# Will this change to a Trainium2 kernel pass its check?

The kernel runs 3 model parts in a row (pythia, gemma, granited) on the 8 cores of one Trainium2 chip. It is written with Tile and Bass and kept as a source tree under src/, which a build step joins into one file. The check builds it, runs it in the instruction-level simulator with the race detector on, and compares the outputs with a reference. The source before the change passes.

## The change

~~~diff
--- a/src/common/arena.py
+++ b/src/common/arena.py
@@ -9,7 +9,9 @@
 G = HA + 20 * KB
 RECV = G + 18 * KB
 RING = RECV + 10 * KB
-RING_END = 191 * KB
+G2 = 173 * KB
+RING_END = G2
+END = G2 + 18 * KB
 class Arena:
     def __init__(self, tc, stack):
         self.sbuf = stack.enter_context(tc.sbuf_pool(name="arena", bufs=1))
--- a/src/common/exchange.py
+++ b/src/common/exchange.py
@@ -1,32 +1,28 @@
-from src.common import arena
-from src.common.env import BF16, GROUPS, P
-def gather(env, out, src, pattern, stream=None, **sizes):
-    with env.tc.collective(replica_groups=GROUPS, shared_outs=[out], sems=1, stream=stream) as cc:
-        (recv,) = cc.sems
-        inc = cc.remote_dma_broadcast_einops(out, src, remote_sem=recv, repeat=pattern, sizes=sizes)
-        cc.wait_inc(recv, inc, acquire=[out])
-def scatter(env, out, src, pattern, stream=None, **sizes):
-    with env.tc.collective(replica_groups=GROUPS, shared_outs=[out], sems=1, stream=stream) as cc:
-        (recv,) = cc.sems
-        inc = cc.remote_dma_broadcast_einops(out, src, remote_sem=recv, rearrange=pattern, sizes=sizes)
-        cc.wait_inc(recv, inc, acquire=[out])
-def to_owners(env, part, stream):
-    recv = env.arena.sb("recv", list(part.shape), BF16, arena.RECV)
-    scatter(env, recv[:], part[:], "R (S p) a c -> S (R p) a c", stream)
-    return recv
+from src.common.env import GROUPS
 class Round:
-    def __init__(self, env, stream, outs):
-        self.env, self.outs, self.turn = env, outs, 0
-        self.opened = env.tc.collective(replica_groups=GROUPS, shared_outs=[o[:] for o in outs], sems=len(outs), stream=stream)
-    def __enter__(self):
+    def __init__(self, env, stream, outs, count):
+        self.turn, self.sent = 0, {}
+        self.opened = env.tc.collective(replica_groups=GROUPS, shared_outs=[o[:] for o in outs], sems=count, stream=stream)
         self.cc = self.opened.__enter__()
-        return self
-    def __exit__(self, *what):
-        return self.opened.__exit__(*what)
-    def gather(self, src, pattern):
-        out, sem = self.outs[self.turn], self.cc.sems[self.turn]
+    def close(self):
+        self.opened.__exit__(None, None, None)
+    def _send(self, out, src, **how):
+        sem = self.cc.sems[self.turn]
+        inc = self.cc.remote_dma_broadcast_einops(out, src, remote_sem=sem, **how)
+        self.sent[self.turn] = (sem, inc, out)
         self.turn += 1
-        inc = self.cc.remote_dma_broadcast_einops(out[:], src, remote_sem=sem, repeat=pattern)
-        self.cc.wait_inc(sem, inc, acquire=[out[:]])
-        return out
+        return self.turn - 1
+    def gather(self, out, src, pattern):
+        return self._send(out, src, repeat=pattern)
+    def scatter(self, out, src, pattern):
+        return self._send(out, src, rearrange=pattern)
+    def arrive(self, turn, block=False):
+        sem, inc, out = self.sent.pop(turn)
+        self.cc.wait_inc(sem, inc, acquire=[out], block_collective=block)
+def gather(env, out, src, pattern, stream):
+    one = Round(env, stream, [out], 1)
+    one.arrive(one.gather(out, src, pattern))
+    one.close()
+def to_owners(ex, recv, part):
+    ex.arrive(ex.scatter(recv[:], part[:], "R (S p) a c -> S (R p) a c"))
 
--- a/src/common/order.py
+++ b/src/common/order.py
@@ -5,11 +5,9 @@
     for gen in gens:
         for _ in gen:
             pass
-def weave(main, *fills, after=None):
+def weave(main, *fills):
     for n, _ in enumerate(main):
         for gen, at, every in fills:
             if n >= at and (n - at) % every == 0:
                 step(gen)
-        if after:
-            after(n)
 
--- a/src/common/owner.py
+++ b/src/common/owner.py
@@ -6,6 +6,7 @@
 BF_AT = [at + 2560 for at in KEEP_AT]
 SQ_AT, T_AT, H_AT, R_AT = (arena.X + 7680 + n for n in (0, 1280, 3840, 5120))
 ROWS_AT = [arena.X + 13312, arena.X + 18432]
+LAST_ROWS_AT = [arena.RECV, arena.RECV + 5120]
 def sum_tokens(env, recv):
     tiles = recv.shape[2] // P
     pieces = []
@@ -13,7 +14,7 @@
         ps = env.state["att"].next("own_sum", [P, n, TOKENS])
         for j in range(n):
             for a in range(2):
-                env.stream.mark = env.nc.tensor.matmul(ps[:, j, 16 * a : 16 * a + 16], lhsT=recv[:, a, P * (lo + j) : P * (lo + j + 1)], rhs=env.consts.token[:], start=True, stop=True)
+                env.nc.tensor.matmul(ps[:, j, 16 * a : 16 * a + 16], lhsT=recv[:, a, P * (lo + j) : P * (lo + j + 1)], rhs=env.consts.token[:], start=True, stop=True)
         pieces.append((ps, lo, n))
     return pieces
 def squares(env, pieces, tiles):
@@ -33,9 +34,9 @@
     return r.unsqueeze(1).to_broadcast([P, n, TOKENS])
 def over_tokens(cols, n):
     return cols.unsqueeze(2).to_broadcast([P, n, TOKENS])
-def rows(env, half, y):
+def rows(env, y, at):
     tiles = y.shape[1]
-    out = env.arena.sb("own_rows", [TOKENS, tiles, P], BF16, ROWS_AT[half])
+    out = env.arena.sb("own_rows", [TOKENS, tiles, P], BF16, at)
     for lo in range(0, tiles, 8):
         n = min(8, tiles - lo)
         ps = env.state["tp"].next("own_rows_t", [TOKENS, n, P], BF16)
@@ -44,8 +45,8 @@
         env.nc.vector.tensor_copy(out=out[:, lo : lo + n, :], in_=ps[:])
         yield
     return out
-def publish(env, half, y, dest):
-    mine = yield from rows(env, half, y)
+def publish(env, half, y, dest, at):
+    mine = yield from rows(env, y, at)
     width = y.shape[1] * P
     every = env.nc.dram_tensor(f"all_{dest.name}{half}", [CORES, TOKENS, width], BF16)
     exchange.gather(env, every[:, :, :], mine[:].rearrange("t k p -> t (k p)"), "R t c -> S R t c", "out")
--- a/src/common/stream.py
+++ b/src/common/stream.py
@@ -1,8 +1,6 @@
 from dataclasses import dataclass
-from concourse import mybir
 from src.common import arena
 from src.common.env import BF16, P
-SYNC = mybir.DependencyInfo(mybir.DependencyClass.Sync, mybir.DependencyReason.DATA)
 @dataclass
 class Load:
     name: str
@@ -11,7 +9,7 @@
     width: int
     pieces: object
     inner: int = 1
-    cut: int = 0
+    run: int = 0
 class Weight:
     def __init__(self, load):
         self.load, self.pages = load, []
@@ -24,14 +22,11 @@
         self.env = env
         self.free = [(arena.RING, arena.RING_END)]
         self.queue, self.held = [], {}
-        self.paced = False
-        self.mark = None
     def add(self, loads):
         for load in loads:
             self.held[load.name] = Weight(load)
             self.queue += [(load, lo) for lo in range(0, load.rows, load.per)]
-        if not self.paced:
-            self.pump()
+        self.pump()
     def give(self, base, end):
         merged = []
         for a, b in sorted(self.free + [(base, end)]):
@@ -40,10 +35,8 @@
             else:
                 merged.append((a, b))
         self.free = merged
-    def tick(self, pages=1):
-        self.pump(pages, self.mark)
-    def pump(self, pages=None, after=None):
-        while self.queue and pages != 0:
+    def pump(self):
+        while self.queue:
             load, lo = self.queue[0]
             hi = min(load.rows, lo + load.per)
             shape = [P, hi - lo, load.width]
@@ -52,17 +45,13 @@
             if at is None:
                 return
             self.queue.pop(0)
-            pages = pages and pages - 1
             self.free = [(a + size if a == at else a, b) for a, b in self.free if (a, b) != (at, at + size)]
             tile = self.env.arena.sb(f"w_{load.name}_{lo}", shape, BF16, at)
             self.held[load.name].pages.append((tile, at, size))
-            step = load.cut or hi - lo
-            for k in range(lo, hi, step):
-                for part, src in load.pieces(tile[:, k - lo : min(hi, k + step) - lo], k, min(hi, k + step)):
-                    dma = self.env.nc.sync.dma_start(out=part, in_=src)
-                    if after:
-                        self.env.tc.add_manual_dep(dma.ins, after.ins.name, SYNC, reason="pace")
-                        after = None
+            for part, src in load.pieces(tile[:], lo, hi):
+                run = load.run or part.shape[-1]
+                for n in range(0, part.shape[-1], run):
+                    self.env.nc.sync.dma_start(out=part[..., n : min(n + run, part.shape[-1])], in_=src[..., n : min(n + run, part.shape[-1])])
     def get(self, name):
         w = self.held[name]
         assert len(w.pages) == -(-w.load.rows // w.load.per), (name, len(w.pages), self.queue[:1], self.free)
@@ -71,8 +60,7 @@
         for name in names:
             for _, at, size in self.held.pop(name).pages:
                 self.give(at, at + size)
-        if not self.paced:
-            self.pump()
+        self.pump()
 def rows_of(src):
     return lambda t, lo, hi: [(t, src[:, lo:hi])]
 
--- a/src/gemma/config.py
+++ b/src/gemma/config.py
@@ -1,9 +1,9 @@
-from src.common.arena import G, HA, NT, X
+from src.common.arena import G2, HA, NT, X
 T, D, HD, FF = 512, 2304, 256, 1152
 KT = D // 128
 EPS = 1e-6
 SCALE, CAP = 0.0625, 50.0
-HT_AT = [G, G + 9216]
+RUN = 256
 QKT_AT = HA
 V_AT = HA + 4096
 MIXT_AT = HA + 6144
@@ -14,7 +14,7 @@
 HID_AT = HA
 GELU_AT = [HA + 18432, HA + 19456]
 ROT_RAW_AT = [X + 20 * 1024, X + 21 * 1024]
-PART_AT = [NT, NT + 10240]
+PART_AT = {"gm_part": [NT, NT + 10240], "gm_down": [G2, G2 + 9216]}
 EIGHT = ("core_a", "core_b", "hbm")
 SHARD = {
     "gemma_w_q": (None, EIGHT),
--- a/src/gemma/mlp.py
+++ b/src/gemma/mlp.py
@@ -4,22 +4,22 @@
 CHUNK = 384
 TILES = CHUNK // P
 def o_loads(env):
-    return [Load("gemma_o", 2, 1, c.D, rows_of(env.ins["gemma_w_o"].rearrange("(k p) n -> p k n", p=P)))]
+    return [Load("gemma_o", 2, 1, c.D, rows_of(env.ins["gemma_w_o"].rearrange("(k p) n -> p k n", p=P)), run=c.RUN)]
 def mlp_loads(env):
     def cols(name, s, k, n):
         src = env.ins[name][:, s * n : (s + 1) * n].rearrange("(k p) n -> p k n", p=P)
-        return Load(f"{name}{s}", k, k // 3, n, rows_of(src))
+        return Load(f"{name}{s}", k, k // 3, n, rows_of(src), run=c.RUN if n > CHUNK else 0)
     pairs = [cols(name, s, c.KT, CHUNK) for s in range(c.FF // CHUNK) for name in ("gemma_w_gate", "gemma_w_up")]
     return pairs + [cols("gemma_w_down", s, c.FF // P, 2 * CHUNK) for s in range(c.D // CHUNK // 2)]
 def rows_out(env, half, name, kt, lhs, rhs, done=lambda s: None):
     nc, st = env.nc, env.state
-    part = st["gm"][f"part{half}"] = env.arena.sb(f"{name}{half}", [P, 2, c.D], BF16, c.PART_AT[half])
+    part = st["gm"][f"part{half}"] = env.arena.sb(f"{name}{half}", [P, 2, c.D], BF16, c.PART_AT[name][half])
     for s in range(c.D // CHUNK):
         for a in range(2):
             toks = slice(P * (2 * half + a), P * (2 * half + a) + P)
             acc = st["acc"].next(name, [P, CHUNK])
             for k in range(kt):
-                env.stream.mark = nc.tensor.matmul(acc[:], lhsT=lhs(k, toks), rhs=rhs(k, s), start=k == 0, stop=k == kt - 1)
+                nc.tensor.matmul(acc[:], lhsT=lhs(k, toks), rhs=rhs(k, s), start=k == 0, stop=k == kt - 1)
             copy = nc.scalar.copy if a else nc.vector.tensor_copy
             copy(out=part[:, a, s * CHUNK : (s + 1) * CHUNK], in_=acc[:])
             if a and half:
@@ -42,7 +42,7 @@
         for j, name in enumerate(names):
             w = env.stream.get(name)
             for k in range(c.KT):
-                env.stream.mark = nc.tensor.matmul(acc[:, j], lhsT=w.at(k, slice(m * P, m * P + P)), rhs=toks[:, k], start=k == 0, stop=k == c.KT - 1)
+                nc.tensor.matmul(acc[:, j], lhsT=w.at(k, slice(m * P, m * P + P)), rhs=toks[:, k], start=k == 0, stop=k == c.KT - 1)
             if j == 0:
                 yield
         g = a.sb("gm_gelu", [P, 256], BF16, c.GELU_AT[m % 2])
--- a/src/gemma/owner.py
+++ b/src/gemma/owner.py
@@ -1,7 +1,14 @@
-from src.common import exchange, owner
+from src.common import arena, exchange, owner
 from src.common.env import ALU, BF16, CORES, F32, P
 from src.gemma import config as c
-def spread(env, half, x, gain):
+def open_round(env, name, width, at, stream):
+    gm = env.state["gm"]
+    recv = env.state["recv"] = env.arena.sb("recv", [P, 2, width], BF16, arena.RECV)
+    gm[name] = [env.arena.sb(f"{name}{half}", [P, CORES, c.KT, owner.TOKENS], BF16, at + 9216 * half) for half in range(2)]
+    env.state["ex"] = exchange.Round(env, stream, [recv, *gm[name]], 4)
+def arrive(env, block=False):
+    env.state["ex"].arrive(env.state["gm"].pop("sent"), block)
+def spread(env, x, gain, into):
     nc, a, gm = env.nc, env.arena, env.state["gm"]
     sq = owner.squares(env, [(x, 0, c.KT)], c.KT)
     yield
@@ -10,14 +17,12 @@
     nc.vector.tensor_tensor(out=t[:], in0=x, in1=owner.over_tiles(r, c.KT), op=ALU.mult)
     h = a.sb("own_h", [P, c.KT, owner.TOKENS], BF16, owner.H_AT)
     nc.vector.tensor_tensor(out=h[:], in0=t[:], in1=owner.over_tokens(gm[gain], c.KT), op=ALU.mult)
-    every = a.sb(f"h_t{half}", [P, CORES, c.KT, owner.TOKENS], BF16, c.HT_AT[half])
-    exchange.gather(env, every[:], h[:], "R f k t -> S f R k t", half)
-    return every
+    gm["sent"] = env.state["ex"].gather(into[:], h[:], "R f k t -> S f R k t")
 def add_normed(env, half, x, gain, out):
     nc, gm = env.nc, env.state["gm"]
-    recv = exchange.to_owners(env, gm[f"part{half}"], half)
+    exchange.to_owners(env.state["ex"], env.state["recv"], gm[f"part{half}"])
     yield
-    pieces = owner.sum_tokens(env, recv)
+    pieces = owner.sum_tokens(env, env.state["recv"])
     sq = owner.squares(env, pieces, c.KT)
     yield
     r = owner.token_rstd(env, sq, c.EPS)
@@ -27,13 +32,12 @@
     nc.vector.tensor_tensor(out=t[:], in0=t[:], in1=owner.over_tokens(gm[gain], c.KT), op=ALU.mult)
     nc.vector.tensor_tensor(out=out, in0=x, in1=t[:], op=ALU.add)
 def enter(env, half):
-    gm = env.state["gm"]
-    gm.setdefault("h", {})[half] = yield from spread(env, half, env.state[f"y0{half}"][:, 0 : c.KT], "g_a")
+    yield from spread(env, env.state[f"y0{half}"][:, 0 : c.KT], "g_a", env.state["gm"]["h"][half])
 def middle(env, half):
     gm = env.state["gm"]
     x2 = gm[f"x2{half}"] = env.arena.sb(f"x2{half}", [P, c.KT, owner.TOKENS], F32, owner.KEEP_AT[half])
     yield from add_normed(env, half, env.state[f"y0{half}"][:, 0 : c.KT], "g_a2", x2[:])
-    gm.setdefault("h2", {})[half] = yield from spread(env, half, x2[:], "g_m")
+    yield from spread(env, x2[:], "g_m", gm["h2"][half])
 def leave(env, half):
     y = env.state[f"y1{half}"] = env.arena.sb(f"y1{half}", [P, c.KT, owner.TOKENS], BF16, owner.BF_AT[half])
     yield from add_normed(env, half, env.state["gm"][f"x2{half}"][:], "g_m2", y[:])
--- a/src/gemma/qkv.py
+++ b/src/gemma/qkv.py
@@ -14,7 +14,7 @@
     acc = env.state["acc"].next("gm_qkv", [P, 2, 256])
     for m in range(2):
         for k in range(c.KT):
-            env.stream.mark = nc.tensor.matmul(acc[:, m], lhsT=w.at(k, slice(m * P, m * P + P)), rhs=toks[:, k], start=k == 0, stop=k == c.KT - 1)
+            nc.tensor.matmul(acc[:, m], lhsT=w.at(k, slice(m * P, m * P + P)), rhs=toks[:, k], start=k == 0, stop=k == c.KT - 1)
         yield acc
     if half == 1:
         env.stream.done(name)
--- a/src/granited/config.py
+++ b/src/granited/config.py
@@ -1,15 +1,16 @@
-from src.common.arena import G, HA, NT
+from src.common.arena import G2, HA, NT, X
 LAYERS, B, D, HEADS, HD, PAST, FF = 3, 32, 2048, 4, 64, 256, 512
 KT = D // 128
 OWN = KT // 8
 EPS = 1e-5
 SCALE = 0.125
 RESIDUAL = 0.5
-CUT = 2048
-ENTRY_AT = NT
-ROUND_AT = [NT + 4096, NT + 11264]
-KT_AT = [G, G + 8192]
-SMALL_AT, SMALL_END = HA + 9216, HA + 20480
+RUN = 256
+ENTRY_AT = NT + 16384
+ROUND_AT = [G2, G2 + 7168]
+KT_AT = [HA + 9216, HA]
+X0_AT = HA + 17408
+SMALL_AT, SMALL_END = X + 13312, X + 23552
 EIGHT = ("core_a", "core_b", "hbm")
 SHARD = {
     "granited_w_q": (None, None, EIGHT),
--- a/src/granited/layers.py
+++ b/src/granited/layers.py
@@ -10,17 +10,18 @@
             fill()
             order.step(keys, turns)
         between(layer)
-        with residual.open_round(env, layer) as ex:
-            key, value = attention.queries(env, layer, feats)
-            mix = attention.run(env, layer, key, value)
-            residual.add(env, mlp.attention_out(env, layer, ex, mix, wait), c.RESIDUAL)
-            feats = residual.share(env, ex, (layer, "g_m"))
-            wait(2)
-            residual.add(env, mlp.run(env, layer, ex, feats, lambda: wait(2)), c.RESIDUAL / 2)
-            if layer < last:
-                feats = residual.share(env, ex, (layer + 1, "g_a"))
-                wait()
-            order.finish(keys)
-            if layer == last:
-                residual.store(env, ex)
+        ex = residual.open_round(env, layer)
+        key, value = attention.queries(env, layer, feats)
+        mix = attention.run(env, layer, key, value)
+        residual.add(env, mlp.attention_out(env, layer, ex, mix, wait), c.RESIDUAL)
+        feats = residual.share(env, ex, (layer, "g_m"))
+        wait(2)
+        residual.add(env, mlp.run(env, layer, ex, feats, lambda: wait(2)), c.RESIDUAL / 2)
+        if layer < last:
+            feats = residual.share(env, ex, (layer + 1, "g_a"))
+            wait()
+        order.finish(keys)
+        if layer == last:
+            residual.store(env, ex)
+        ex.close()
 
--- a/src/granited/mlp.py
+++ b/src/granited/mlp.py
@@ -8,10 +8,10 @@
     tiles = CORES * n
     for m in range(c.OWN):
         for k in range(tiles):
-            env.stream.mark = nc.tensor.matmul(acc[:, m, :], lhsT=w.at(k, slice(m * P, m * P + P)), rhs=every[:, k // n, k % n, :], start=k == 0, stop=k == tiles - 1)
+            nc.tensor.matmul(acc[:, m, :], lhsT=w.at(k, slice(m * P, m * P + P)), rhs=every[:, k // n, k % n, :], start=k == 0, stop=k == tiles - 1)
     return acc
 def attention_out(env, layer, ex, mix, fill):
-    every = ex.gather(mix[:], "R f k t -> S f R k t")
+    every = ex.share(mix, "R f k t -> S f R k t")
     fill()
     acc = own_columns(env, "gr_o", weights.get(env, layer, "w_o"), every)
     weights.done(env, layer, "w_o")
@@ -37,7 +37,7 @@
     nc.vector.tensor_tensor(out=u[:], in0=u[:], in1=g[:], op=ALU.mult)
     hid = tile("hid", [P, n, c.B], BF16)
     nc.vector.scalar_tensor_tensor(out=hid[:], in0=t[:], scalar=1.0, in1=u[:], op0=ALU.add, op1=ALU.mult)
-    every = ex.gather(hid[:], "R f k t -> S f R k t")
+    every = ex.share(hid, "R f k t -> S f R k t")
     fill()
     out = own_columns(env, "gr_down", weights.get(env, layer, "w_down"), every)
     weights.done(env, layer, "w_down")
--- a/src/granited/residual.py
+++ b/src/granited/residual.py
@@ -1,5 +1,5 @@
 from concourse import bass
-from src.common import exchange, norm
+from src.common import arena, exchange, norm
 from src.common.env import ACT, ALU, BF16, CORES, F32, P
 from src.granited import config as c
 class Feats:
@@ -9,18 +9,30 @@
     nc, a, st = env.nc, env.arena, env.state["gr"]
     own = st["small"].tile("entry", [P, c.KT, 16], BF16)
     nc.vector.tensor_copy(out=own[:], in_=env.state["y10"][:, 0 : c.KT, 0:16])
-    every = a.sb("gr_entry", [P, CORES, c.KT, 16], BF16, c.ENTRY_AT)
-    exchange.gather(env, every[:], own[:], "R f k t -> S f R k t", "g0")
+    every, ex = env.state["entry"], env.state["ex"]
+    env.state["entry_sent"] = ex.gather(every[:], own[:], "R f k t -> S f R k t")
     yield
-    raw = st["small"].tile("x0", [P, c.KT, 2, 16], BF16)
+    raw = a.sb("gr_x0", [P, c.KT, 2, 16], BF16, c.X0_AT)
     nc.vector.tensor_copy(out=raw[:], in_=every[:, 0:2].rearrange("f r k p -> f k r p"))
-    gained = st["small"].tile("x0g", [P, c.KT, c.B], BF16)
+    gained = a.sb("gr_x0g", [P, c.KT, c.B], BF16, c.X0_AT + 1024)
     flat = raw[:].rearrange("f k r p -> f k (r p)")
     nc.vector.tensor_tensor(out=gained[:], in0=flat, in1=st["cols"][:, 0 : c.KT].unsqueeze(2).to_broadcast([P, c.KT, c.B]), op=ALU.mult)
     from_all = st["x"] = st["small"].tile("x", [P, c.OWN, c.B], F32)
     pid = nc.vector.partition_id()
     nc.vector.tensor_copy(out=from_all[:], in_=flat[:, bass.ds(pid * c.OWN, c.OWN), :])
     st["entry"] = Feats(lambda k: gained[:, k, :], flat)
+class LayerRound(exchange.Round):
+    def __init__(self, env, stream, outs, count):
+        super().__init__(env, stream, outs, count)
+        self.outs = iter(outs)
+    def share(self, src, pattern):
+        out = next(self.outs)
+        self.arrive(self.gather(out[:], src[:], pattern))
+        return out
+def open_entry(env):
+    recv = env.state["recv"] = env.arena.sb("recv", [P, 2, 2304], BF16, arena.RECV)
+    every = env.state["entry"] = env.arena.sb("gr_entry", [P, CORES, c.KT, 16], BF16, c.ENTRY_AT)
+    env.state["ex"] = exchange.Round(env, "c", [recv, every], 3)
 def open_round(env, layer):
     last = layer == c.LAYERS - 1
     shapes = [(2,), (2, c.OWN), (c.FF // P,), (c.OWN,) if last else (2, c.OWN)]
@@ -28,7 +40,7 @@
     for n, shape in enumerate(shapes):
         outs.append(env.arena.sb(f"gr_all{n}", [P, CORES, *shape, c.B], BF16, at))
         at += 2048 if n else 1024
-    return exchange.Round(env, f"g{layer % 2}", outs)
+    return LayerRound(env, f"g{layer % 2}", outs, 4)
 def add(env, acc, scale):
     st = env.state["gr"]
     env.nc.vector.scalar_tensor_tensor(out=st["x"][:], in0=acc[:], scalar=scale, in1=st["x"][:], op0=ALU.mult, op1=ALU.add)
@@ -39,7 +51,7 @@
     for j in range(c.OWN):
         nc.vector.tensor_scalar_mul(out=pay[:, 0, j, :], in0=st["x"][:, j, :], scalar1=st["cols"][:, at + j : at + j + 1])
     nc.scalar.copy(out=pay[:, 1], in_=st["x"][:])
-    every = ex.gather(pay[:], "R f g k t -> S f R g k t")
+    every = ex.share(pay, "R f g k t -> S f R g k t")
     return Feats(lambda k: every[:, k // c.OWN, 0, k % c.OWN, :], every[:, :, 1])
 def squares(env, feats):
     sq = env.state["gr"]["small"].tile("sq", [P, c.KT, c.B], BF16)
@@ -59,7 +71,7 @@
     nc, a, st = env.nc, env.arena, env.state["gr"]
     xb = st["small"].tile("xb", [P, c.OWN, c.B], BF16)
     nc.vector.tensor_copy(out=xb[:], in_=st["x"][:])
-    every = ex.gather(xb[:], "R f k t -> S f R k t")
+    every = ex.share(xb, "R f k t -> S f R k t")
     rows = a.sb("gr_rows", [c.B, c.KT, P], BF16, c.ENTRY_AT)
     for h in range(2):
         ps = env.state["tp"].next("gr_rows_t", [c.B, 8, P], BF16)
--- a/src/granited/weights.py
+++ b/src/granited/weights.py
@@ -7,7 +7,7 @@
     rows = lambda ap: ap.rearrange("(k p) n -> p k n", p=P)
     def one(name, src, per, inner=1):
         _, n, width = src.shape
-        return Load(f"gr{layer}_{name}", n, per, width, rows_of(src), inner=inner, cut=max(1, c.CUT // (2 * width)))
+        return Load(f"gr{layer}_{name}", n, per, width, rows_of(src), inner=inner, run=c.RUN)
     def cache(name):
         return one(name, get(name)[:, 0].rearrange("b (s h) e -> s b (h e)", h=2), 16)
     down = get("w_down").rearrange("(r p m) n -> p r (m n)", p=P, m=4)
--- a/src/pythia/owner.py
+++ b/src/pythia/owner.py
@@ -18,10 +18,11 @@
     x = env.state[f"py_res{half}"] = env.arena.sb(f"xof{half}", [P, c.KT, owner.TOKENS], F32, owner.KEEP_AT[half])
     nc.vector.tensor_tensor(out=x[:], in0=ps[:], in1=owner.over_tokens(env.state["py"]["out_bias"][:], c.KT), op=ALU.add)
 def run(env, half):
+    ex = env.state["ex"]
     x = env.state[f"py_res{half}"]
     y = env.state[f"y0{half}"] = env.arena.sb(f"y0{half}", [P, c.KT, owner.TOKENS], BF16, owner.BF_AT[half])
-    recv = exchange.to_owners(env, env.state[f"py_part{half}"], half)
+    exchange.to_owners(ex, env.state["recv"], env.state[f"py_part{half}"])
     yield
-    for ps, lo, n in owner.sum_tokens(env, recv):
+    for ps, lo, n in owner.sum_tokens(env, env.state["recv"]):
         env.nc.vector.tensor_tensor(out=y[:, lo : lo + n], in0=ps[:], in1=x[:, lo : lo + n], op=ALU.add)
 
--- a/src/schedule.py
+++ b/src/schedule.py
@@ -90,70 +90,65 @@
         for half in range(2):
             yield
             py_owner.residual(env, half)
+    gm_owner.open_round(env, "h", c.D, arena.G, "a")
     weave(py_mlp.out(env, 0), (prepare(), 1, 1))
     own = st["own_chain"] = [chain(py_owner.run(env, half), gm_owner.enter(env, half)) for half in range(2)]
     step(own[0])
-    stream.mark = None
-    def late(n):
-        stream.paced = n >= 8
-    weave(py_mlp.out(env, 1), (own[0], 3, 1), after=late)
+    weave(py_mlp.out(env, 1), (own[0], 3, 1))
 def gemma(env):
     st, stream = env.state, env.stream
     own = st["own_chain"]
     finish(own[0])
+    gm_owner.arrive(env, block=True)
     step(own[1])
-    tick = lambda *at: lambda n: stream.tick() if n in at else None
-    publish = owner.publish(env, 0, st["y00"], env.outs[0])
     gm_qkv.start(env)
-    weave(gm_qkv.run(env, 0), (own[1], 3, 1), after=tick(3, 4))
+    weave(gm_qkv.run(env, 0), (own[1], 3, 1))
     attention = [gm_attention.run(env, half) for half in range(2)]
     gm_qkv.turn_values(env, 0)
     step(attention[0])
     finish(own[1])
-    finish(attention[0])
-    weave(gm_mlp.attention_out(env, 0), (publish, 3, 3))
+    gm_owner.arrive(env)
+    st["ex"].close()
+    gm_owner.open_round(env, "h2", gm_config.D, arena.G2, "b")
+    finish(attention[0], gm_mlp.attention_out(env, 0))
     middle = [gm_owner.middle(env, half) for half in range(2)]
     step(middle[0])
-    weave(gm_qkv.run(env, 1), (middle[0], 3, 1), after=tick(3, 4))
-    finish(publish)
-    publish = owner.publish(env, 1, st["y01"], env.outs[0])
+    weave(gm_qkv.run(env, 1), (middle[0], 3, 1))
+    stream.give(arena.G, arena.RECV)
+    stream.pump()
     gm_qkv.turn_values(env, 1)
     step(attention[1])
     step(middle[0])
     step(attention[1])
-    finish(middle[0], attention[1])
-    weave(gm_mlp.attention_out(env, 1), (publish, 3, 3))
+    finish(middle[0], attention[1], gm_mlp.attention_out(env, 1))
+    gm_owner.arrive(env, block=True)
     step(middle[1])
+    stream.give(arena.NT, gr_config.ENTRY_AT)
+    stream.pump()
     gm_mlp.start(env)
-    weave(gm_mlp.gate_up(env, 0, 0), (middle[1], 3, 1), after=tick(0, 1, 2, 3, 4))
+    weave(gm_mlp.gate_up(env, 0, 0), (middle[1], 3, 1))
     weave(gm_mlp.gate_up(env, 0, 1), (middle[1], 0, 1))
     finish(middle[1])
-    stream.paced = False
-    stream.pump()
+    gm_owner.arrive(env)
+    st["ex"].close()
     gr_tables.fetch(env)
-    for half, s in ((1, 0), (1, 1), (0, 2), (1, 2)):
-        weave(gm_mlp.gate_up(env, half, s), (publish, 2, 2))
-    finish(publish)
+    publish = [owner.publish(env, half, st[f"y0{half}"], env.outs[0], owner.ROWS_AT[half]) for half in range(2)]
+    for n, (half, s) in enumerate(((1, 0), (1, 1), (0, 2), (1, 2))):
+        weave(gm_mlp.gate_up(env, half, s), (publish[n // 2], 2, 2))
+    finish(*publish)
+    gr_residual.open_entry(env)
     gr_tables.build(env)
     finish(gm_mlp.down(env, 0))
     leave = [gm_owner.leave(env, half) for half in range(2)]
     step(leave[0])
     keys = gr_attention.turn_keys(env, 0)
-    def start():
-        yield from leave[0]
-        yield from gr_residual.enter(env)
-    st["gr_start"] = start()
-    weave(gm_mlp.down(env, 1), (st["gr_start"], 4, 2), (keys, 1, 3))
+    start = st["gr_start"] = chain(leave[0], gr_residual.enter(env))
+    weave(gm_mlp.down(env, 1), (start, 4, 2), (keys, 1, 3))
     finish(keys)
-    stream.give(arena.HA, gr_config.SMALL_AT)
-    stream.pump()
+    st["ex"].arrive(st["entry_sent"], block=True)
     step(leave[1])
-    def rest():
-        yield from leave[1]
-        stream.give(arena.RECV, arena.RING)
-        stream.give(*arena.CONSTS["gemma"])
-        stream.pump()
-    st["gm_leave"] = rest()
+    st["gm_leave"] = leave[1]
+    st["ex"].close()
 def granited(env):
     st = env.state
     finish(st["gr_start"])
@@ -161,7 +156,8 @@
     def between(layer):
         if layer == 1:
             finish(st["gm_leave"])
-            out.extend(owner.publish(env, half, st[f"y1{half}"], env.outs[1]) for half in range(2))
+            env.stream.give(*arena.CONSTS["gemma"])
+            out.extend(owner.publish(env, half, st[f"y1{half}"], env.outs[1], owner.LAST_ROWS_AT[half]) for half in range(2))
             for o in out:
                 step(o, 4)
     gr_layers.run(env, lambda: step(st["gm_leave"]), between)
~~~

## Review

No result has been printed yet; the change moves the ring's end, merges collectives into rounds and drops pacing. Where do the offsets of src/common/arena.py lie, and how does the arena place tiles at fixed addresses?

~~~text
$ cat -n src/common/arena.py | sed -n '1,60p'
1	from src.common.env import BF16, F32
2	BANK = 2048
3	KB = 1024
4	CONSTS = {"common": (0, 4 * KB), "pythia": (4 * KB, 9 * KB), "gemma": (9 * KB, 14 * KB), "granited": (4 * KB, 9 * KB)}
5	ACT0 = 14 * KB
6	X = ACT0
7	NT = X + 24 * KB
8	HA = NT + 20 * KB
9	G = HA + 20 * KB
10	RECV = G + 18 * KB
11	RING = RECV + 10 * KB
12	RING_END = 191 * KB
13	class Arena:
14	    def __init__(self, tc, stack):
15	        self.sbuf = stack.enter_context(tc.sbuf_pool(name="arena", bufs=1))
16	        self.psum = stack.enter_context(tc.psum_pool(name="banks", bufs=1))
17	        self.top = {layer: start for layer, (start, _) in CONSTS.items()}
18	    def sb(self, name, shape, dtype, at):
19	        return self.sbuf.tile(list(shape), dtype, name=name, tag=f"{name}@{at}", offset=at)
20	    def bank(self, name, bank, shape, dtype=F32):
21	        return self.psum.tile(list(shape), dtype, name=name, tag=f"{name}@{bank}", offset=bank * BANK)
22	    def const(self, layer, name, shape, dtype):
23	        at = self.top[layer]
24	        self.top[layer] = at + bytes_of(shape, dtype)
25	        assert self.top[layer] <= CONSTS[layer][1], (name, self.top[layer])
26	        return self.sb(f"{layer}_{name}", shape, dtype, at)
27	def bytes_of(shape, dtype):
28	    size = 2 if dtype == BF16 else 4
29	    for n in shape[1:]:
30	        size *= n
31	    return (size + 31) // 32 * 32
32	class Banks:
33	    def __init__(self, arena, banks):
34	        self.arena, self.banks, self.turn = arena, banks, 0
35	    def next(self, name, shape, dtype=F32):
36	        bank = self.banks[self.turn % len(self.banks)]
37	        self.turn += 1
38	        return self.arena.bank(name, bank, shape, dtype)
~~~

Tiles are placed at explicit offsets: X=14 KB, NT=38, HA=58, G=78, RECV=96, RING=106, and the ring's old end is 191 KB; the change ends it at 173 KB. What do lines 81 to 160 of src/schedule.py give as the order around the changed hunks?

~~~text
$ cat -n src/schedule.py | sed -n '81,160p'
81	    weave(py_mlp.up(env), (fills := fill(), 0, 1))
82	    finish(fills)
83	    st["acc"] = acc
84	    for half in range(2):
85	        py_owner.fetch_x(env, half)
86	    def prepare():
87	        py_owner.bias(env, split(rows_to_columns(env, "common", "biases", biases), names, c.KT))
88	        yield
89	        yield from gm_tables.build(env, split(rows_to_columns(env, "gemma", "gains", gains), gm_tables.GAINS, gm_config.KT))
90	        for half in range(2):
91	            yield
92	            py_owner.residual(env, half)
93	    weave(py_mlp.out(env, 0), (prepare(), 1, 1))
94	    own = st["own_chain"] = [chain(py_owner.run(env, half), gm_owner.enter(env, half)) for half in range(2)]
95	    step(own[0])
96	    stream.mark = None
97	    def late(n):
98	        stream.paced = n >= 8
99	    weave(py_mlp.out(env, 1), (own[0], 3, 1), after=late)
100	def gemma(env):
101	    st, stream = env.state, env.stream
102	    own = st["own_chain"]
103	    finish(own[0])
104	    step(own[1])
105	    tick = lambda *at: lambda n: stream.tick() if n in at else None
106	    publish = owner.publish(env, 0, st["y00"], env.outs[0])
107	    gm_qkv.start(env)
108	    weave(gm_qkv.run(env, 0), (own[1], 3, 1), after=tick(3, 4))
109	    attention = [gm_attention.run(env, half) for half in range(2)]
110	    gm_qkv.turn_values(env, 0)
111	    step(attention[0])
112	    finish(own[1])
113	    finish(attention[0])
114	    weave(gm_mlp.attention_out(env, 0), (publish, 3, 3))
115	    middle = [gm_owner.middle(env, half) for half in range(2)]
116	    step(middle[0])
117	    weave(gm_qkv.run(env, 1), (middle[0], 3, 1), after=tick(3, 4))
118	    finish(publish)
119	    publish = owner.publish(env, 1, st["y01"], env.outs[0])
120	    gm_qkv.turn_values(env, 1)
121	    step(attention[1])
122	    step(middle[0])
123	    step(attention[1])
124	    finish(middle[0], attention[1])
125	    weave(gm_mlp.attention_out(env, 1), (publish, 3, 3))
126	    step(middle[1])
127	    gm_mlp.start(env)
128	    weave(gm_mlp.gate_up(env, 0, 0), (middle[1], 3, 1), after=tick(0, 1, 2, 3, 4))
129	    weave(gm_mlp.gate_up(env, 0, 1), (middle[1], 0, 1))
130	    finish(middle[1])
131	    stream.paced = False
132	    stream.pump()
133	    gr_tables.fetch(env)
134	    for half, s in ((1, 0), (1, 1), (0, 2), (1, 2)):
135	        weave(gm_mlp.gate_up(env, half, s), (publish, 2, 2))
136	    finish(publish)
137	    gr_tables.build(env)
138	    finish(gm_mlp.down(env, 0))
139	    leave = [gm_owner.leave(env, half) for half in range(2)]
140	    step(leave[0])
141	    keys = gr_attention.turn_keys(env, 0)
142	    def start():
143	        yield from leave[0]
144	        yield from gr_residual.enter(env)
145	    st["gr_start"] = start()
146	    weave(gm_mlp.down(env, 1), (st["gr_start"], 4, 2), (keys, 1, 3))
147	    finish(keys)
148	    stream.give(arena.HA, gr_config.SMALL_AT)
149	    stream.pump()
150	    step(leave[1])
151	    def rest():
152	        yield from leave[1]
153	        stream.give(arena.RECV, arena.RING)
154	        stream.give(*arena.CONSTS["gemma"])
155	        stream.pump()
156	    st["gm_leave"] = rest()
157	def granited(env):
158	    st = env.state
159	    finish(st["gr_start"])
160	    out = []
~~~

Those lines gave the order; pacing was used. Hazards named now: (a) recv is written twice per round, (b) gr_entry may be read before st["entry_sent"] arrives, (c) G, NT, HA, X and G2 tiles may overlap live ones, (d) the 67 KB ring may lack pages. How does src/gemma/mlp.py order its yields in rows_out, gate_up and down, which set how far the woven generators are advanced?

~~~text
$ cat -n src/gemma/mlp.py | sed -n '1,75p'
1	from src.common.env import ACT, ALU, BF16, P
2	from src.common.stream import Load, rows_of
3	from src.gemma import config as c
4	CHUNK = 384
5	TILES = CHUNK // P
6	def o_loads(env):
7	    return [Load("gemma_o", 2, 1, c.D, rows_of(env.ins["gemma_w_o"].rearrange("(k p) n -> p k n", p=P)))]
8	def mlp_loads(env):
9	    def cols(name, s, k, n):
10	        src = env.ins[name][:, s * n : (s + 1) * n].rearrange("(k p) n -> p k n", p=P)
11	        return Load(f"{name}{s}", k, k // 3, n, rows_of(src))
12	    pairs = [cols(name, s, c.KT, CHUNK) for s in range(c.FF // CHUNK) for name in ("gemma_w_gate", "gemma_w_up")]
13	    return pairs + [cols("gemma_w_down", s, c.FF // P, 2 * CHUNK) for s in range(c.D // CHUNK // 2)]
14	def rows_out(env, half, name, kt, lhs, rhs, done=lambda s: None):
15	    nc, st = env.nc, env.state
16	    part = st["gm"][f"part{half}"] = env.arena.sb(f"{name}{half}", [P, 2, c.D], BF16, c.PART_AT[half])
17	    for s in range(c.D // CHUNK):
18	        for a in range(2):
19	            toks = slice(P * (2 * half + a), P * (2 * half + a) + P)
20	            acc = st["acc"].next(name, [P, CHUNK])
21	            for k in range(kt):
22	                env.stream.mark = nc.tensor.matmul(acc[:], lhsT=lhs(k, toks), rhs=rhs(k, s), start=k == 0, stop=k == kt - 1)
23	            copy = nc.scalar.copy if a else nc.vector.tensor_copy
24	            copy(out=part[:, a, s * CHUNK : (s + 1) * CHUNK], in_=acc[:])
25	            if a and half:
26	                done(s)
27	            yield
28	def attention_out(env, half):
29	    mixt, w = env.state["gm"]["mixt"], env.stream.get("gemma_o")
30	    yield from rows_out(env, half, "gm_part", 2, lambda k, toks: mixt[:, k, toks], lambda k, s: w.at(k, slice(s * CHUNK, (s + 1) * CHUNK)))
31	    if half:
32	        env.stream.done("gemma_o")
33	def start(env):
34	    env.state["gm"]["hid"] = env.arena.sb("gm_hid", [P, c.FF // P, c.T], BF16, c.HID_AT)
35	def gate_up(env, half, s):
36	    nc, st, a = env.nc, env.state, env.arena
37	    gm = st["gm"]
38	    toks = gm["h2"][half][:].rearrange("f r k (a p) -> f k a r p", a=2)
39	    names = [f"gemma_w_gate{s}", f"gemma_w_up{s}"]
40	    for m in range(TILES):
41	        acc = st["acc"].next("gm_gu", [P, 2, 256])
42	        for j, name in enumerate(names):
43	            w = env.stream.get(name)
44	            for k in range(c.KT):
45	                env.stream.mark = nc.tensor.matmul(acc[:, j], lhsT=w.at(k, slice(m * P, m * P + P)), rhs=toks[:, k], start=k == 0, stop=k == c.KT - 1)
46	            if j == 0:
47	                yield
48	        g = a.sb("gm_gelu", [P, 256], BF16, c.GELU_AT[m % 2])
49	        nc.scalar.activation(out=g[:], in_=acc[:, 0], func=ACT.Gelu_apprx_tanh)
50	        nc.vector.tensor_tensor(out=gm["hid"][:, TILES * s + m, 256 * half : 256 * half + 256], in0=acc[:, 1], in1=g[:], op=ALU.mult)
51	        yield
52	    if half:
53	        env.stream.done(*names)
54	def down(env, half):
55	    hid, get = env.state["gm"]["hid"], env.stream.get
56	    def done(s):
57	        if s % 2:
58	            env.stream.done(f"gemma_w_down{s // 2}")
59	    def rhs(k, s):
60	        return get(f"gemma_w_down{s // 2}").at(k, slice((s % 2) * CHUNK, (s % 2 + 1) * CHUNK))
61	    yield from rows_out(env, half, "gm_down", c.FF // P, lambda k, toks: hid[:, k, toks], rhs, done)
~~~

For hazard (c): what are the lives and yields of turn_keys and the queries in src/granited/attention.py, against KT_AT and the new X0_AT?

~~~text
$ cat -n src/granited/attention.py | sed -n '1,75p'
1	from src.common.env import ACT, ALU, AXX, BF16, F32, P
2	from src.granited import config as c
3	from src.granited import residual, weights
4	def turn_keys(env, layer):
5	    nc, st = env.nc, env.state["gr"]
6	    k = weights.get(env, layer, "k_past")
7	    kt = st["kt", layer] = env.arena.sb("gr_kt", [P, c.B, P], BF16, c.KT_AT[layer % 2])
8	    for g in range(c.B // 8):
9	        ps = env.state["tp"].next("gr_kt", [P, 8, P], BF16)
10	        for j in range(8):
11	            nc.tensor.transpose(ps[:, j, :], k.at(8 * g + j), env.consts.ident[:])
12	        copy = nc.scalar.copy if g % 2 else nc.vector.tensor_copy
13	        copy(out=kt[:, 8 * g : 8 * g + 8, :], in_=ps[:])
14	        yield
15	    weights.done(env, layer, "k_past")
16	def queries(env, layer, feats):
17	    nc, st, tile = env.nc, env.state["gr"], env.state["gr"]["small"].tile
18	    residual.squares(env, feats)
19	    acc = env.state["acc"].next("gr_qkv", [P, 3, c.B])
20	    q, k_new, v_new = (weights.get(env, layer, name) for name in ("w_q", "w_k", "w_v"))
21	    for n, (out, w, cols) in enumerate(((acc[:, 0], q, slice(0, P)), (acc[:, 1], q, slice(P, 2 * P)), (acc[0:64, 2], k_new, slice(None)), (acc[64:128, 2], v_new, slice(None)))):
22	        for k in range(c.KT):
23	            nc.tensor.matmul(out, lhsT=w.at(k, cols), rhs=feats.gained(k), start=k == 0, stop=k == c.KT - 1)
24	        if n == 1:
25	            r = residual.token_rstd(env)
26	    weights.done(env, layer, "w_q", "w_k", "w_v")
27	    raw = tile("qkv", [P, 3, c.B], BF16)
28	    nc.scalar.copy(out=raw[:], in_=acc[:])
29	    sel = env.state["att"].next("gr_sel", [P, 4, 3, c.B])
30	    for d in range(4):
31	        nc.tensor.matmul(sel[:, d], lhsT=st["sel"][:, d].rearrange("p h s e -> p (h s e)"), rhs=raw[:], start=True, stop=True)
32	    t = tile("rot", [P, 2, 3, c.B], F32)
33	    nc.vector.tensor_scalar_mul(out=t[:], in0=sel[:, 2:4], scalar1=st["rot"][:, 1:2])
34	    nc.vector.scalar_tensor_tensor(out=t[:], in0=sel[:, 0:2], scalar=st["rot"][:, 0:1], in1=t[:], op0=ALU.mult, op1=ALU.add)
35	    for h in range(2):
36	        rows = slice(64 * h, 64 * h + 64)
37	        out = st["bd"][rows, :, h, :].rearrange("p b (j d) -> p d j b", d=2)
38	        nc.vector.tensor_tensor(out=out, in0=t[rows, :, 0:2, :], in1=r[rows].unsqueeze(1).unsqueeze(1).to_broadcast([64, 2, 2, c.B]), op=ALU.mult)
39	    key, value = tile("key", [64, c.B], BF16), tile("value", [64, c.B], BF16)
40	    nc.vector.tensor_tensor(out=key[:], in0=t[0:64, 0, 2], in1=r[0:64], op=ALU.mult)
41	    nc.vector.tensor_tensor(out=value[:], in0=sel[0:64, 1, 2], in1=r[0:64], op=ALU.mult)
42	    return key, value
43	def run(env, layer, key, value):
44	    nc, st, tile = env.nc, env.state["gr"], env.state["gr"]["small"].tile
45	    acc, bd = env.state["acc"], st["bd"]
46	    kt, v = st["kt", layer], weights.get(env, layer, "v_past")
47	    scores = acc.next("gr_st", [P, c.B, 2, c.HEADS])
48	    for b in range(c.B):
49	        nc.tensor.matmul(scores[:, b], lhsT=kt[:, b, :], rhs=bd[:, b], start=True, stop=True)
50	    prod = tile("prod", [64, c.B, c.HEADS], BF16)
51	    nc.vector.tensor_tensor(out=prod[:], in0=bd[0:64, :, 0, :], in1=key[:].unsqueeze(2).to_broadcast([64, c.B, c.HEADS]), op=ALU.mult)
52	    flat = tile("scores", [P, 2, c.B, c.HEADS], F32)
53	    nc.scalar.copy(out=flat[:], in_=scores[:].rearrange("s b h g -> s h b g"))
54	    s = env.state["att"].next("gr_s", [P, c.PAST + 1])
55	    for h in range(2):
56	        nc.tensor.transpose(s[:, h * P : h * P + P], flat[:, h].rearrange("s b g -> s (b g)"), st["ident"][:])
57	    nc.tensor.matmul(s[:, c.PAST :], lhsT=prod[:].rearrange("e b g -> e (b g)"), rhs=env.consts.ones[0:64, 0:1], start=True, stop=True)
58	    col = tile("cols", [P, 4], F32)
59	    neg, bias, total, inv = (col[:, j : j + 1] for j in range(4))
60	    nc.vector.tensor_reduce(out=neg, in_=s[:], axis=AXX, op=ALU.max, negate=True)
61	    nc.vector.tensor_single_scalar(out=bias, in_=neg, scalar=c.SCALE, op=ALU.mult)
62	    p = tile("p", [P, c.PAST + 1], BF16)
63	    nc.scalar.activation(out=p[:], in_=s[:], func=ACT.Exp, bias=bias, scale=c.SCALE, accum_out=total)
64	    nc.vector.reciprocal(out=inv, in_=total)
65	    nc.vector.tensor_scalar_mul(out=p[:], in0=p[:], scalar1=inv)
66	    ps = env.state["tp"].next("gr_pt", [P, 2, P], BF16)
67	    for h in range(2):
68	        nc.tensor.transpose(ps[:, h, :], p[:, h * P : h * P + P], env.consts.ident[:])
69	    pt = tile("pt", [P, c.B, 2, c.HEADS], BF16)
70	    nc.vector.tensor_copy(out=pt[:].rearrange("s b h g -> s h b g"), in_=ps[:].rearrange("s h (b g) -> s h b g", g=c.HEADS))
71	    diag = tile("diag", [P, P], BF16)
72	    nc.vector.tensor_scalar_mul(out=diag[:], in0=env.consts.ident[:], scalar1=p[:, c.PAST :])
73	    wide = env.state["tp"].next("gr_pnew", [64, c.B, c.HEADS])
74	    nc.tensor.matmul(wide[:].rearrange("e b g -> e (b g)"), lhsT=env.consts.ones[:, 0:64], rhs=diag[:], start=True, stop=True)
75	    new = tile("new", [64, c.B, c.HEADS], F32)
~~~

Which collective members in lib/ show what block_collective, acquire, opening and closing of a collective do?

~~~text
$ grep -rnE 'block_collective|shared_outs|def collective' lib/concourse
(library or docs, not printed)
~~~

What do lines 725 to 804 of lib/concourse/tile.py say of wait_inc and its checks?

~~~text
$ cat -n lib/concourse/tile.py | sed -n '725,804p'
(library or docs, not printed)
~~~

How does src/common/stream.py place pages, needed to work the smaller ring through?

~~~text
$ cat -n src/common/stream.py | sed -n '1,80p'
1	from dataclasses import dataclass
2	from concourse import mybir
3	from src.common import arena
4	from src.common.env import BF16, P
5	SYNC = mybir.DependencyInfo(mybir.DependencyClass.Sync, mybir.DependencyReason.DATA)
6	@dataclass
7	class Load:
8	    name: str
9	    rows: int
10	    per: int
11	    width: int
12	    pieces: object
13	    inner: int = 1
14	    cut: int = 0
15	class Weight:
16	    def __init__(self, load):
17	        self.load, self.pages = load, []
18	    def at(self, k, cols=slice(None)):
19	        unit, j = divmod(k, self.load.inner)
20	        n = self.load.width // self.load.inner
21	        return self.pages[unit // self.load.per][0][:, unit % self.load.per, j * n : (j + 1) * n][:, cols]
22	class Stream:
23	    def __init__(self, env):
24	        self.env = env
25	        self.free = [(arena.RING, arena.RING_END)]
26	        self.queue, self.held = [], {}
27	        self.paced = False
28	        self.mark = None
29	    def add(self, loads):
30	        for load in loads:
31	            self.held[load.name] = Weight(load)
32	            self.queue += [(load, lo) for lo in range(0, load.rows, load.per)]
33	        if not self.paced:
34	            self.pump()
35	    def give(self, base, end):
36	        merged = []
37	        for a, b in sorted(self.free + [(base, end)]):
38	            if merged and merged[-1][1] == a:
39	                merged[-1] = (merged[-1][0], b)
40	            else:
41	                merged.append((a, b))
42	        self.free = merged
43	    def tick(self, pages=1):
44	        self.pump(pages, self.mark)
45	    def pump(self, pages=None, after=None):
46	        while self.queue and pages != 0:
47	            load, lo = self.queue[0]
48	            hi = min(load.rows, lo + load.per)
49	            shape = [P, hi - lo, load.width]
50	            size = arena.bytes_of(shape, BF16)
51	            at = next((a for a, b in self.free if b - a >= size), None)
52	            if at is None:
53	                return
54	            self.queue.pop(0)
55	            pages = pages and pages - 1
56	            self.free = [(a + size if a == at else a, b) for a, b in self.free if (a, b) != (at, at + size)]
57	            tile = self.env.arena.sb(f"w_{load.name}_{lo}", shape, BF16, at)
58	            self.held[load.name].pages.append((tile, at, size))
59	            step = load.cut or hi - lo
60	            for k in range(lo, hi, step):
61	                for part, src in load.pieces(tile[:, k - lo : min(hi, k + step) - lo], k, min(hi, k + step)):
62	                    dma = self.env.nc.sync.dma_start(out=part, in_=src)
63	                    if after:
64	                        self.env.tc.add_manual_dep(dma.ins, after.ins.name, SYNC, reason="pace")
65	                        after = None
66	    def get(self, name):
67	        w = self.held[name]
68	        assert len(w.pages) == -(-w.load.rows // w.load.per), (name, len(w.pages), self.queue[:1], self.free)
69	        return w
70	    def done(self, *names):
71	        for name in names:
72	            for _, at, size in self.held.pop(name).pages:
73	                self.give(at, at + size)
74	        if not self.paced:
75	            self.pump()
76	def rows_of(src):
77	    return lambda t, lo, hi: [(t, src[:, lo:hi])]
~~~

The lines showed first-fit pages; in the change, arrive(entry_sent) stands after the weave of down(env, 1). What do lines 1 to 40 of src/gemma/owner.py show as the yields that leave[0] takes before gr_residual.enter begins?

~~~text
$ cat -n src/gemma/owner.py | sed -n '1,40p'
1	from src.common import exchange, owner
2	from src.common.env import ALU, BF16, CORES, F32, P
3	from src.gemma import config as c
4	def spread(env, half, x, gain):
5	    nc, a, gm = env.nc, env.arena, env.state["gm"]
6	    sq = owner.squares(env, [(x, 0, c.KT)], c.KT)
7	    yield
8	    r = owner.token_rstd(env, sq, c.EPS)
9	    t = a.sb("own_t", [P, c.KT, owner.TOKENS], F32, owner.T_AT)
10	    nc.vector.tensor_tensor(out=t[:], in0=x, in1=owner.over_tiles(r, c.KT), op=ALU.mult)
11	    h = a.sb("own_h", [P, c.KT, owner.TOKENS], BF16, owner.H_AT)
12	    nc.vector.tensor_tensor(out=h[:], in0=t[:], in1=owner.over_tokens(gm[gain], c.KT), op=ALU.mult)
13	    every = a.sb(f"h_t{half}", [P, CORES, c.KT, owner.TOKENS], BF16, c.HT_AT[half])
14	    exchange.gather(env, every[:], h[:], "R f k t -> S f R k t", half)
15	    return every
16	def add_normed(env, half, x, gain, out):
17	    nc, gm = env.nc, env.state["gm"]
18	    recv = exchange.to_owners(env, gm[f"part{half}"], half)
19	    yield
20	    pieces = owner.sum_tokens(env, recv)
21	    sq = owner.squares(env, pieces, c.KT)
22	    yield
23	    r = owner.token_rstd(env, sq, c.EPS)
24	    t = env.arena.sb("own_t", [P, c.KT, owner.TOKENS], F32, owner.T_AT)
25	    for ps, lo, n in pieces:
26	        nc.vector.tensor_tensor(out=t[:, lo : lo + n], in0=ps[:], in1=owner.over_tiles(r, n), op=ALU.mult)
27	    nc.vector.tensor_tensor(out=t[:], in0=t[:], in1=owner.over_tokens(gm[gain], c.KT), op=ALU.mult)
28	    nc.vector.tensor_tensor(out=out, in0=x, in1=t[:], op=ALU.add)
29	def enter(env, half):
30	    gm = env.state["gm"]
31	    gm.setdefault("h", {})[half] = yield from spread(env, half, env.state[f"y0{half}"][:, 0 : c.KT], "g_a")
32	def middle(env, half):
33	    gm = env.state["gm"]
34	    x2 = gm[f"x2{half}"] = env.arena.sb(f"x2{half}", [P, c.KT, owner.TOKENS], F32, owner.KEEP_AT[half])
35	    yield from add_normed(env, half, env.state[f"y0{half}"][:, 0 : c.KT], "g_a2", x2[:])
36	    gm.setdefault("h2", {})[half] = yield from spread(env, half, x2[:], "g_m")
37	def leave(env, half):
38	    y = env.state[f"y1{half}"] = env.arena.sb(f"y1{half}", [P, c.KT, owner.TOKENS], BF16, owner.BF_AT[half])
39	    yield from add_normed(env, half, env.state["gm"][f"x2{half}"][:], "g_m2", y[:])
~~~

How do step, finish and weave in src/common/order.py count steps of a generator?

~~~text
$ cat -n src/common/order.py | sed -n '1,20p'
1	def step(gen, n=1):
2	    for _ in range(n):
3	        next(gen, None)
4	def finish(*gens):
5	    for gen in gens:
6	        for _ in gen:
7	            pass
8	def weave(main, *fills, after=None):
9	    for n, _ in enumerate(main):
10	        for gen, at, every in fills:
11	            if n >= at and (n - at) % every == 0:
12	                step(gen)
13	        if after:
14	            after(n)
~~~

What do lines 1 to 70 of src/granited/residual.py show between the gather of gr_entry and its first read?

~~~text
$ cat -n src/granited/residual.py | sed -n '1,70p'
1	from concourse import bass
2	from src.common import exchange, norm
3	from src.common.env import ACT, ALU, BF16, CORES, F32, P
4	from src.granited import config as c
5	class Feats:
6	    def __init__(self, gained, raw):
7	        self.gained, self.raw = gained, raw
8	def enter(env):
9	    nc, a, st = env.nc, env.arena, env.state["gr"]
10	    own = st["small"].tile("entry", [P, c.KT, 16], BF16)
11	    nc.vector.tensor_copy(out=own[:], in_=env.state["y10"][:, 0 : c.KT, 0:16])
12	    every = a.sb("gr_entry", [P, CORES, c.KT, 16], BF16, c.ENTRY_AT)
13	    exchange.gather(env, every[:], own[:], "R f k t -> S f R k t", "g0")
14	    yield
15	    raw = st["small"].tile("x0", [P, c.KT, 2, 16], BF16)
16	    nc.vector.tensor_copy(out=raw[:], in_=every[:, 0:2].rearrange("f r k p -> f k r p"))
17	    gained = st["small"].tile("x0g", [P, c.KT, c.B], BF16)
18	    flat = raw[:].rearrange("f k r p -> f k (r p)")
19	    nc.vector.tensor_tensor(out=gained[:], in0=flat, in1=st["cols"][:, 0 : c.KT].unsqueeze(2).to_broadcast([P, c.KT, c.B]), op=ALU.mult)
20	    from_all = st["x"] = st["small"].tile("x", [P, c.OWN, c.B], F32)
21	    pid = nc.vector.partition_id()
22	    nc.vector.tensor_copy(out=from_all[:], in_=flat[:, bass.ds(pid * c.OWN, c.OWN), :])
23	    st["entry"] = Feats(lambda k: gained[:, k, :], flat)
24	def open_round(env, layer):
25	    last = layer == c.LAYERS - 1
26	    shapes = [(2,), (2, c.OWN), (c.FF // P,), (c.OWN,) if last else (2, c.OWN)]
27	    at, outs = c.ROUND_AT[layer % 2], []
28	    for n, shape in enumerate(shapes):
29	        outs.append(env.arena.sb(f"gr_all{n}", [P, CORES, *shape, c.B], BF16, at))
30	        at += 2048 if n else 1024
31	    return exchange.Round(env, f"g{layer % 2}", outs)
32	def add(env, acc, scale):
33	    st = env.state["gr"]
34	    env.nc.vector.scalar_tensor_tensor(out=st["x"][:], in0=acc[:], scalar=scale, in1=st["x"][:], op0=ALU.mult, op1=ALU.add)
35	def share(env, ex, gain):
36	    nc, st = env.nc, env.state["gr"]
37	    pay = st["small"].tile("pay", [P, 2, c.OWN, c.B], BF16)
38	    at = st["gains"][gain]
39	    for j in range(c.OWN):
40	        nc.vector.tensor_scalar_mul(out=pay[:, 0, j, :], in0=st["x"][:, j, :], scalar1=st["cols"][:, at + j : at + j + 1])
41	    nc.scalar.copy(out=pay[:, 1], in_=st["x"][:])
42	    every = ex.gather(pay[:], "R f g k t -> S f R g k t")
43	    return Feats(lambda k: every[:, k // c.OWN, 0, k % c.OWN, :], every[:, :, 1])
44	def squares(env, feats):
45	    sq = env.state["gr"]["small"].tile("sq", [P, c.KT, c.B], BF16)
46	    raw = feats.raw
47	    out = sq[:] if len(raw.shape) == 3 else sq[:].rearrange("f (r k) t -> f r k t", k=c.OWN)
48	    env.nc.vector.tensor_tensor(out=out, in0=raw, in1=raw, op=ALU.mult)
49	    env.state["gr"]["sq"] = sq
50	def token_rstd(env):
51	    nc, st = env.nc, env.state["gr"]
52	    ps = env.state["tp"].next("gr_ms", [P, c.B])
53	    for k in range(c.KT):
54	        nc.tensor.matmul(ps[:], lhsT=env.consts.ones[:], rhs=st["sq"][:, k, :], start=k == 0, stop=k == c.KT - 1)
55	    r = st["small"].tile("rstd", [P, c.B], F32)
56	    norm.rstd(env, r[:], ps[:], c.D, c.EPS, st["small"].tile("rstd_tmp", [P, 2, c.B], F32))
57	    return r
58	def store(env, ex):
59	    nc, a, st = env.nc, env.arena, env.state["gr"]
60	    xb = st["small"].tile("xb", [P, c.OWN, c.B], BF16)
61	    nc.vector.tensor_copy(out=xb[:], in_=st["x"][:])
62	    every = ex.gather(xb[:], "R f k t -> S f R k t")
63	    rows = a.sb("gr_rows", [c.B, c.KT, P], BF16, c.ENTRY_AT)
64	    for h in range(2):
65	        ps = env.state["tp"].next("gr_rows_t", [c.B, 8, P], BF16)
66	        for j in range(8):
67	            k = 8 * h + j
68	            nc.tensor.transpose(ps[:, j, :], every[:, k // c.OWN, k % c.OWN, :], env.consts.ident[:])
69	        nc.vector.tensor_copy(out=rows[:, 8 * h : 8 * h + 8], in_=ps[:])
70	    nc.sync.dma_start(out=env.outs[2], in_=rows[:].rearrange("t k p -> t (k p)"))
~~~

The weave steps the chain at n = 4, 6, 8 and 10, so at n = 8 gr_entry is read ahead of the wait traced later: hazard (b) opens. Hazard (d) is still open. Which page sizes and done points do lines 1 to 60 of src/pythia/mlp.py give?

~~~text
$ cat -n src/pythia/mlp.py | sed -n '1,60p'
1	from src.common.env import ACT, ALU, BF16, P
2	from src.common.stream import Load, rows_of
3	from src.pythia import config as c
4	UP_COLS = 256
5	DEFER = 8
6	def up_loads(env):
7	    src = env.ins["pythia_w_up"].rearrange("(k p) n -> p k n", p=P)
8	    return [Load(f"py_up{s}", c.KT, 10, UP_COLS, rows_of(src[:, :, s * UP_COLS : (s + 1) * UP_COLS])) for s in range(c.FF // UP_COLS)]
9	def up(env):
10	    nc, st = env.nc, env.state
11	    hid = st["py_hid"] = env.arena.sb("hid", [P, c.FF // P, c.T], BF16, c.HID_AT)
12	    for m in range(c.FF // P):
13	        acc = st["acc"].next("up_acc", [P, c.T])
14	        slab = m * P // UP_COLS
15	        w = env.stream.get(f"py_up{slab}")
16	        at = m * P % UP_COLS
17	        bias = st["py"]["b_up"][:, m : m + 1]
18	        for k in range(c.KT):
19	            nc.tensor.matmul(acc[:], lhsT=w.at(k, slice(at, at + P)), rhs=st["py_h_m"][:, k, :], start=k == 0, stop=k == c.KT - 1)
20	            if k == c.KT // 2 - 1:
21	                yield
22	        if at + P == UP_COLS:
23	            env.stream.done(f"py_up{slab}")
24	        if m < DEFER:
25	            nc.vector.tensor_single_scalar(out=hid[:, m, :], in_=acc[:], scalar=bias, op=ALU.add)
26	        else:
27	            nc.scalar.activation(out=hid[:, m, :], in_=acc[:], func=ACT.Gelu_apprx_tanh, bias=bias)
28	        yield
29	def gelu(env):
30	    hid = env.state["py_hid"]
31	    for m in range(DEFER):
32	        env.nc.scalar.activation(out=hid[:, m, :], in_=hid[:, m, :], func=ACT.Gelu_apprx_tanh)
33	def out_loads(env):
34	    w_o, n = env.ins["pythia_w_o"], c.OUT_CHUNK
35	    src = env.ins["pythia_w_down"].rearrange("(k p) n -> p k n", p=P)
36	    down = [Load(f"py_down{s}", c.FF // P, 5, n, rows_of(src[:, :, s * n : (s + 1) * n])) for s in range(c.D // n)]
37	    o = Load("py_o", 3, 1, c.D, lambda t, lo, hi: [(t[0 : min(P, 320 - P * lo), 0], w_o[P * lo : min(320, P * hi), :])])
38	    return [down[0], o, *down[1:]]
39	def out(env, half):
40	    nc, st = env.nc, env.state
41	    part = st[f"py_part{half}"] = env.arena.sb(f"part{half}", [P, 2, c.D], BF16, c.PART_AT[half])
42	    n, kf = c.OUT_CHUNK, c.FF // P
43	    w_o = env.stream.get("py_o")
44	    for s in range(c.D // n):
45	        w_d = env.stream.get(f"py_down{s}")
46	        for a in range(2):
47	            toks = slice(P * (2 * half + a), P * (2 * half + a) + P)
48	            acc = st["acc"].next("out_acc", [P, n])
49	            for k in range(kf):
50	                nc.tensor.matmul(acc[:], lhsT=st["py_hid"][:, k, toks], rhs=w_d.at(k), start=k == 0, stop=False)
51	            for k, rows in enumerate((P, P, 64)):
52	                nc.tensor.matmul(acc[:], lhsT=st["py_mixt"][0:rows, k, toks], rhs=w_o.at(k, slice(s * n, (s + 1) * n))[0:rows], start=False, stop=k == 2)
53	            copy = nc.scalar.copy if a else nc.vector.tensor_copy
54	            copy(out=part[:, a, s * n : (s + 1) * n], in_=acc[:])
55	            if a and half == 1:
56	                env.stream.done(f"py_down{s}", *(["py_o"] if s == c.D // n - 1 else []))
57	            yield
~~~

All 13 pages of 5120 bytes fit by the worked first-fit order (the 2560-byte hole merges once up0 ends), so hazard (d) closes for Pythia, supposing OUT_CHUNK is 512. Which values does src/ give to OUT_CHUNK and to the gemma qkv loads, on which the page work rests?

~~~text
$ grep -rnE 'OUT_CHUNK =|Load\(f?"gemma|Load\(|entry_sent|gr_start' src
src/pythia/config.py:9:OUT_CHUNK = 512
src/pythia/mlp.py:8:    return [Load(f"py_up{s}", c.KT, 10, UP_COLS, rows_of(src[:, :, s * UP_COLS : (s + 1) * UP_COLS])) for s in range(c.FF // UP_COLS)]
src/pythia/mlp.py:36:    down = [Load(f"py_down{s}", c.FF // P, 5, n, rows_of(src[:, :, s * n : (s + 1) * n])) for s in range(c.D // n)]
src/pythia/mlp.py:37:    o = Load("py_o", 3, 1, c.D, lambda t, lo, hi: [(t[0 : min(P, 320 - P * lo), 0], w_o[P * lo : min(320, P * hi), :])])
src/pythia/qkv.py:24:    return [Load("py_qkv", c.KT, SLAB, c.QKV, lambda t, lo, hi: [(t[:, :, j * n : (j + 1) * n], src[:, lo:hi]) for j, src in enumerate(srcs)])]
src/schedule.py:145:    st["gr_start"] = start()
src/schedule.py:146:    weave(gm_mlp.down(env, 1), (st["gr_start"], 4, 2), (keys, 1, 3))
src/schedule.py:159:    finish(st["gr_start"])
src/gemma/mlp.py:7:    return [Load("gemma_o", 2, 1, c.D, rows_of(env.ins["gemma_w_o"].rearrange("(k p) n -> p k n", p=P)))]
src/gemma/mlp.py:11:        return Load(f"{name}{s}", k, k // 3, n, rows_of(src))
src/gemma/qkv.py:5:    one = lambda name: Load(name, c.KT, 9, c.HD, rows_of(env.ins[name].rearrange("(k p) n -> p k n", p=P)))
src/granited/weights.py:10:        return Load(f"gr{layer}_{name}", n, per, width, rows_of(src), inner=inner, cut=max(1, c.CUT // (2 * width)))
~~~

The lookup showed OUT_CHUNK is 512, which closes Pythia's ring count. Which result does the check give for the read of gr_entry that is traced ahead of its wait?

## Verdict

1. Exchanges become rounds opened early; sending and waiting part, pacing goes, the ring shrinks to 67 KB, and G, NT, X and G2 get other tiles.
2. recv is written twice per round. Each core's gather depends on its reads of recv, and an executed wait (block=True) stands before each second scatter: closed.
3. Ring: Pythia's 13 output pages of 5120 bytes fit first-fit, worked from src/pythia/mlp.py. Later fragmentation was only estimated and stays open, low.
4. LAST_ROWS_AT on recv follows finish(gm_leave). gr_kt ends at HA+17408, where X0_AT begins: closed.
5. gr_entry: before, exchange.gather announced wait_inc with acquire before the yield in gr_residual.enter, so the copy after it waited. Now enter only sends; the wait is traced in src/schedule.py after the weave of down(env, 1) and finish(keys). down yields 12 times, so start is stepped at n = 4, 6, 8, 10. leave[0], stepped once before, reaches its second yield at 4; at 6 it ends and enter sends and yields; at 8 tensor_copy reads every[:, 0:2].
6. The wait that acquires gr_entry is traced after Vector's copy, so the copy may read gr_entry while ranks 0 and 1 still write it remotely. Nothing orders the two. This weighs most: a data race; an unwritten-bytes report is the less likely form.

Forecast: data race.

## The check

~~~text
tile_stack_pythia_gemma_granited.py: 29 modules, 1396 lines
E   concourse.bass_interp.WorkerRaceCondition: Worker process crashed during simulation: 1 (exit code 1), 2 (exit code 1), 3 (exit code 1), 4 (exit code 1), 5 (exit code 1), 6 (exit code 1), 7 (exit code 1), 8 (exit code 1)
E   Worker 1 raised bass_rust.RaceCondition: Multi-core race on gr_entry_3477: prior op issued by core 0, current op issued by core 0 (detected on core 0)
E   READ(gr_entry_3477) without proper synchronization with prior op WRITE(gr_entry_3477) that updates collective_3_88 to 18, but this READ only waited on collective_3_88 >= 16.
E   Prior Instruction I-3813 :  PL RemoteDMABroadcastHostgenTriggerAnt wait:S[DVE_88]>=428 out=[dt.bfloat16@gr_entry_3477_set:[[2048, 128], [1, 2048]]] in=[dt.bfloat16@gr_entry_3811_set:[[256, 128], [1, 256]]] contiguous_bytes=512 remote_sem=104 remote_sem_name=collective_3_88 local_sem_update=SyncUpdate(sync_type='semaphore', id=129, ant_name='DMAHOSTGEN0_88', update_mode='sem-add-imm', update_value=16, update_reg=None) src_stride_d=0 src_stride_i=262144 src_stride_j=0 dst_stride_s=512 dst_stride_i=262144 dst_stride_j=0 dim_i=128 dim_j=1 dst_shared=False cce=0 cce_dtype=0 replica_group_size=8 port_peer_only=False  layer=timed_kernel
E   Current Instruction I-3862 : DVE TensorCopy wait:S[DMAHOSTGEN0_88]>=80 out=[dt.bfloat16@gr_x0_3861_set:[[512, 128], [1, 512]]] in=[dt.bfloat16@gr_entry_3477_set:[[2048, 128], [16, 16], [256, 2], [1, 16]]]  update:S[DVE_88]++1 layer=timed_kernel
E   Prior WRITE AP: PhysicalAccessPattern(ap=[[2048, 128], [1, 256]], offset=0, dtype=dt.bfloat16, dynamic_ap_info=None, memref='gr_entry_3477', memsetref='gr_entry_3477_set', shape_register=None, bass_ap=None)
E   Current READ AP: PhysicalAccessPattern(ap=[[2048, 128], [16, 16], [256, 2], [1, 16]], offset=0, dtype=dt.bfloat16, dynamic_ap_info=None, memref='gr_entry_3477', memsetref='gr_entry_3477_set', shape_register=None, bass_ap=None)
E   Shadow view of prior WRITE:273
E   Shadow view of current READ:2017
E   Prior Instruction Traceback:
E     File "test_sim_stack_pythia_gemma_granited.py", line 1161, in test_tile_stack_pythia_gemma_granited
E       _rtest()
E     File "test_sim_stack_pythia_gemma_granited.py", line 867, in test_tile_stack_pythia_gemma_granited
E       _ret = tile_stack_pythia_gemma_granited_kernel(tc, ins, outs)
E     File "src/main.py:8, in tile_stack_pythia_gemma_granited_kernel
E       schedule__run(tc, ins, outs)
E     File "src/schedule.py:35, in schedule__run
E       schedule__gemma(env)
E     File "src/schedule.py:146, in schedule__gemma
E       common_order__weave(gemma_mlp__down(env, 1), (start, 4, 2), (keys, 1, 3))
E     File "src/common/order.py:12, in common_order__weave
E       common_order__step(gen)
E     File "src/common/order.py:3, in common_order__step
E       next(gen, None)
E     File "src/granited/residual.py:13, in granited_residual__enter
E       env.state["entry_sent"] = ex.gather(every[:], own[:], "R f k t -> S f R k t")
E     File "src/common/exchange.py:16, in gather
E       return self._send(out, src, repeat=pattern)
E     File "src/common/exchange.py:11, in _send
E       inc = self.cc.remote_dma_broadcast_einops(out, src, remote_sem=sem, **how)
E     File "concourse/tile.py", line 989, in remote_dma_broadcast_einops
E     File "concourse/bass.py", line 830, in remote_dma_broadcast_einops
E   Current Instruction Traceback:
E     File "test_sim_stack_pythia_gemma_granited.py", line 1161, in test_tile_stack_pythia_gemma_granited
E       _rtest()
E     File "test_sim_stack_pythia_gemma_granited.py", line 867, in test_tile_stack_pythia_gemma_granited
E       _ret = tile_stack_pythia_gemma_granited_kernel(tc, ins, outs)
E     File "src/main.py:8, in tile_stack_pythia_gemma_granited_kernel
...
E     File "src/granited/residual.py:16, in granited_residual__enter
E       nc.vector.tensor_copy(out=raw[:], in_=every[:, 0:2].rearrange("f r k p -> f k r p"))
E   caused by RuntimeError: in instruction I-3862: OpDebugInfo(OpDebugInfoData { op_name: None, tensorizer_id: None, filename: Some("tile_stack_pythia_gemma_granited.py"), lineno: Some(594), bass_funcname: Some("granited_residual__enter"), kernel_name: Some("test_tile_stack_pythia_gemma_granited:timed_kernel"), 
E   (The other workers' errors are in this exception's `raised`, and on stderr.)
1 failed
~~~

## Finding the cause

The check answered that the run fails at gr_entry: the copy at line 16 of src/granited/residual.py waited on collective_3_88 for 16, while the broadcast brings it to 18. Does tracing the executed wait inside enter, ahead of that copy and of the second scatter, let the check pass?

The race detector names a READ of gr_entry by DVE TensorCopy (src/granited/residual.py line 16) that waited on collective_3_88 >= 16, while the WRITE by the broadcast of line 13 brings that semaphore to 18. The weave at line 146 of src/schedule.py steps start at n = 4, 6, 8 and 10: enter sends at n = 6 and copies every[:, 0:2] at n = 8. The arrival is announced by st["ex"].arrive(st["entry_sent"], block=True), which the change put after that weave and after finish(keys). The copy was traced before that announcement and waited on collective_3_88 only for 16. Before the change, exchange.gather announced it before enter yielded.

~~~diff
--- a/src/granited/residual.py
+++ b/src/granited/residual.py
@@ -10,8 +10,9 @@
     own = st["small"].tile("entry", [P, c.KT, 16], BF16)
     nc.vector.tensor_copy(out=own[:], in_=env.state["y10"][:, 0 : c.KT, 0:16])
     every, ex = env.state["entry"], env.state["ex"]
-    env.state["entry_sent"] = ex.gather(every[:], own[:], "R f k t -> S f R k t")
+    sent = ex.gather(every[:], own[:], "R f k t -> S f R k t")
     yield
+    ex.arrive(sent, block=True)
     raw = a.sb("gr_x0", [P, c.KT, 2, 16], BF16, c.X0_AT)
     nc.vector.tensor_copy(out=raw[:], in_=every[:, 0:2].rearrange("f r k p -> f k r p"))
     gained = a.sb("gr_x0g", [P, c.KT, c.B], BF16, c.X0_AT + 1024)
--- a/src/schedule.py
+++ b/src/schedule.py
@@ -145,7 +145,6 @@
     start = st["gr_start"] = chain(leave[0], gr_residual.enter(env))
     weave(gm_mlp.down(env, 1), (start, 4, 2), (keys, 1, 3))
     finish(keys)
-    st["ex"].arrive(st["entry_sent"], block=True)
     step(leave[1])
     st["gm_leave"] = leave[1]
     st["ex"].close()
~~~

The copy of gr_entry should wait for all of the gather's arrivals on collective_3_88, and the wait executed on Pool should stand before the scatter of leave[1]. The check likely passes; the part worked least is the placement of the gemma and granited pages in the smaller ring.

~~~text
tile_stack_pythia_gemma_granited.py: 29 modules, 1396 lines
Relative error of output 0 in the simulator: 4.063e-03
Relative error of output 1 in the simulator: 6.368e-03
Relative error of output 2 in the simulator: 7.577e-03
1 passed
~~~

The fix was run again with one part left out at a time (lines of the changed kernel):
- src/granited/residual.py:13: needed; without it: E   NameError: name 'sent' is not defined
- src/granited/residual.py:15: needed; without it: E   concourse.tile_slot_turns.TwoHolders: two holders share a slot of the ring of collective semaphores, or a kept semaphore: I-4921, InstRemoteDMABroadcastHostgenTriggerAnt from src/common/exchange.p
- src/schedule.py:148: needed; without it: E   KeyError: 'entry_sent'

## Why

In the changed kernel, gr_residual.enter sent the gather into gr_entry and yielded. The weave of down(env, 1) in src/schedule.py then stepped it on to the tensor_copy at line 16 of src/granited/residual.py, while the arrive for that gather was traced after the weave and finish(keys). The check raised RaceCondition: the copy had waited on collective_3_88 for 16, but the broadcast's write brings it to 18. Moving the arrive, with block=True, into enter between the yield and the copy made the check pass. Both placements used block=True, so these two runs do not isolate whether this copy needs it. In these runs, the copy out of gr_entry raced when the gather's wait was traced after it, and held when the wait was traced between the send and the copy.

Read before the verdict: src/common/arena.py:1-60, src/schedule.py:81-160, src/gemma/mlp.py:1-75, src/granited/attention.py:1-75, lib/concourse/tile.py:725-804, src/common/stream.py:1-80, src/gemma/owner.py:1-40, src/common/order.py:1-20, src/granited/residual.py:1-70, src/pythia/mlp.py:1-60.
